# Will this change to a Trainium2 kernel pass its check?

The kernel runs 3 model parts in a row (pythia1b, helium, granmoe) on the 8 cores of one Trainium2 chip. It is written with Tile and Bass and kept as a source tree under src/, which a build step joins into one file. The check builds it, runs it in the instruction-level simulator with the race detector on, and compares the outputs with a reference. The source before the change passes.

## The change

~~~diff
--- a/src/schedule.py
+++ b/src/schedule.py
@@ -64,6 +64,7 @@
     section.finish("x_own", k.small["rest"].now())
     section.finish("rows_2", k.small["biases"].now())
     section.finish("send_h", k.now("act"))
+    section.finish("piece_b send_early send_x stats turn row_max row_sum norm_scale moments", k.gate_up_done)
 def forget_first(k):
     k.hid_ready, k.joined = {key: None for key in k.hid_ready}, [None] * 7
     k.mixed = k.folded_early = k.keys_repeated = k.cleared = k.kept = None
@@ -112,6 +113,7 @@
     exchange.gather(k, "x", k.a["send_x"], k.a["recv_x"], k.shared, arrival(k, "read"))
 def end_of_layer_two(k):
     k.stream.feed(g_load.values(k) + g_load.output(k), arrival(k, "x"), sent(k, "rows_early"))
+    k.pe.wait_ge(k.counts["pe"].sem, 9999)
     take(h_body.down_lane(k, 0))
     h_body.send_lane(k, 0)
 def layer_three(k):
~~~

## Review

The change adds a section.finish for nine names at k.gate_up_done and a k.pe.wait_ge on the pe count at 9999 in end_of_layer_two. What do lines 1 to 80 of src/schedule.py show about the order of the sections?

~~~text
$ cat -n src/schedule.py | sed -n '1,80p'
1	from src.common import consts, exchange, store, vectors
2	from src.common.exchange import arrival, row_transfer, sent
3	from src.common.kit import take
4	from src.common.shapes import OWN
5	from src.granmoe import body as g_body
6	from src.granmoe import finish as g_finish
7	from src.granmoe import load as g_load
8	from src.granmoe import prepare
9	from src.granmoe import project
10	from src.helium import body as h_body
11	from src.helium import load as h_load
12	from src.pythia1b import load, norm, prompt, second
13	def run(k):
14	    with k.open("constants", ends=("pool",)):
15	        consts.emit(k)
16	        norm.constants(k)
17	        prepare.constants(k)
18	    with k.open("first") as section:
19	        layer_one(k)
20	        layer_two(k)
21	        finish_first(k, section)
22	        store.rows_landed(k, section, "rows_b")
23	        store.rows_landed(k, section, "rows_early", k.piece_early)
24	    store.prompt_b(k)
25	    store.prompt_early(k)
26	    with k.open("second") as section:
27	        forget_first(k)
28	        end_of_layer_two(k)
29	        layer_three(k)
30	        section.finish("rows_h0", k.pieces_h[0])
31	        section.finish("rows_h1", k.pieces_h[1])
32	        section.finish("g_part recv_z", k.part_z)
33	        section.finish("g_rows", k.residual_kept)
34	        section.finish("rows_late", *k.pieces_late)
35	    stored(k, "rows_h0", store.helium_0)
36	    stored(k, "rows_h1", store.helium_1)
37	    stored(k, "rows_late", store.prompt_late)
38	    with k.open("final"):
39	        g_finish.fold(k, 1)
40	        exchange.all_sent(k)
41	    store.decoded(k)
42	def finish_first(k, section):
43	    section.finish("hid_b", k.keys_read)
44	    section.finish("h_hid h_root", k.joined[6])
45	    section.finish("w_o w_down recv_x", k.now("pe"))
46	    section.finish("h_down", k.now("pe"))
47	    for bank in k.banks[:4]:
48	        section.finish(f"bank{bank.number}", *bank.free)
49	    section.finish("x w_v w_q w_k h_a h_m w_up", k.up_done)
50	    section.finish("w_gate h_up_lo h_up_hi h_in0 h_in1 recv_b0 recv_b1", k.gate_up_done)
51	    section.finish("rows_8 rows_1 row_trig trig_raw rope_tab rope_tmp junk q_t k_t v_r probs probs_t", k.gate_up_done)
52	    section.finish("g_wq g_wk g_wv f_tmp send_b h_sq", k.gate_up_done)
53	    section.finish("recv_early own_early fold_tmp", k.piece_early)
54	    section.finish("k_past", k.keys_read)
55	    section.finish("hid_a", k.hid_ready[0, 7])
56	    section.finish("mix_t", k.mixed)
57	    section.finish("own_b", k.folded_b)
58	    section.finish("f_q f_k f_v", k.weights_folded)
59	    section.finish("keys_t", k.keys_repeated)
60	    section.finish("recv_y0 recv_y1", k.h_in_ready[1, 7])
61	    section.finish("y_last", k.kept)
62	    section.finish("recv_z", k.parts_cleared)
63	    section.finish("g_x g_mix", k.cleared)
64	    section.finish("x_own", k.small["rest"].now())
65	    section.finish("rows_2", k.small["biases"].now())
66	    section.finish("send_h", k.now("act"))
67	def forget_first(k):
68	    k.hid_ready, k.joined = {key: None for key in k.hid_ready}, [None] * 7
69	    k.mixed = k.folded_early = k.keys_repeated = k.cleared = k.kept = None
70	def stored(k, rows, out):
71	    with k.open(rows) as section:
72	        store.rows_landed(k, section, rows)
73	    out(k)
74	def layer_one(k):
75	    for sp_half, act_half in zip(load.prompt(k, 0), load.prompt(k, 1)):
76	        k.stream.load(k.sp, *sp_half)
77	        k.stream.load(k.act, *act_half)
78	    vectors.load_gains(k)
79	    vectors.load_small(k)
80	    k.stream.feed(load.projections(k) + load.up(k) + load.out(k))
~~~

The change adds a wait on k.counts["pe"].sem for 9999. Where in src/ are counts, wait_ge and 9999 set and used, so that the meaning of that wait can be read?

~~~text
$ grep -rnE 'counts\b|wait_ge|9999' src
src/common/kit.py:12:        self.counts = {name: Count(self, "count_" + name) for name in ENGINES}
src/common/kit.py:18:    def all_counts(self):
src/common/kit.py:19:        return [*self.counts.values(), *self.stream.slots, *self.small.values()]
src/common/kit.py:25:        return self.counts[engine].mark(inst)
src/common/kit.py:31:        return self.counts[engine].now()
src/common/order.py:35:        for count in k.all_counts():
src/common/order.py:57:        ends = [k.counts[name].now() for name in self.ends if k.counts[name].value]
src/common/order.py:65:        for c in k.all_counts():
src/common/order.py:76:            engine.wait_ge(mark.sem, mark.value)
src/common/exchange.py:37:                k.pool.wait_ge(mark.sem, mark.value)
~~~

Waits exist in order.py line 76 and exchange.py line 37, and 9999 appears nowhere else in src/. The grep pointed to order.py for all_counts, ends and wait_ge. What do its lines show about section.finish, the end of a section and any clearing of the counts?

~~~text
$ cat -n src/common/order.py | sed -n '1,80p'
1	from typing import NamedTuple
2	ENGINES = ("pe", "act", "dve", "pool", "sp")
3	class Mark(NamedTuple):
4	    sem: object
5	    value: int
6	    section: str | None
7	class Count:
8	    def __init__(self, k, name, step=1):
9	        self.k, self.sem, self.step, self.value = k, k.tc.alloc_semaphore(name), step, 0
10	    def mark(self, inst):
11	        inst.then_inc(self.sem, self.step)
12	        self.value += self.step
13	        return self.now()
14	    def now(self):
15	        return Mark(self.sem, self.value, self.k.section.name)
16	class Bank:
17	    def __init__(self, number):
18	        self.number, self.free = number, ()
19	class Past(dict):
20	    def __missing__(self, name):
21	        return None
22	class Section:
23	    def __init__(self, k, name, ends):
24	        self.k, self.name, self.ends, self.finished = k, name, ends, {}
25	    def finish(self, names, *marks):
26	        for name in names.split():
27	            self.finished[name] = marks
28	    def finish_loads(self, names):
29	        for name in names.split():
30	            self.finished[name] = self.k.stream.marks(name)
31	    def __enter__(self):
32	        k = self.k
33	        assert k.section is None
34	        k.section, k.seen = self, {}
35	        for count in k.all_counts():
36	            count.value = 0
37	        for bank in k.banks:
38	            bank.free = ()
39	        k.a.touched.clear()
40	        k.loaded = Past()
41	        self.done = {}
42	        k.tc.no_sync_barrier()
43	        self.critical = k.tc.tile_critical(name=self.name, done=self.done)
44	        self.critical.__enter__()
45	        return self
46	    def __exit__(self, kind, value, trace):
47	        k = self.k
48	        if kind is None:
49	            self.list_done()
50	        k.section = None
51	        stop = self.critical.__exit__(kind, value, trace)
52	        if kind is None:
53	            k.tc.no_sync_barrier()
54	        return stop
55	    def list_done(self):
56	        k = self.k
57	        ends = [k.counts[name].now() for name in self.ends if k.counts[name].value]
58	        lists = {(m.sem, m.value): [] for marks in self.finished.values() for m in marks}
59	        free = {f"bank{b.number}": b.free for b in k.banks}
60	        for name in sorted(k.a.touched):
61	            marks = self.finished.get(name) or free.get(name) or ends
62	            for mark in marks:
63	                assert mark.section == self.name, f"{name}: finished at a mark of section {mark.section}"
64	                lists.setdefault((mark.sem, mark.value), []).append(k.a.whole(name))
65	        for c in k.all_counts():
66	            if c.value:
67	                lists.setdefault((c.sem, c.value), [])
68	        self.done.update(lists)
69	def hold(k, engine, marks):
70	    for mark in marks:
71	        if mark is None:
72	            continue
73	        assert mark.section in (None, k.section.name), f"a mark of section {mark.section} is waited for in {k.section.name}"
74	        key = (id(engine), id(mark.sem))
75	        if k.seen.get(key, 0) < mark.value:
76	            engine.wait_ge(mark.sem, mark.value)
77	            k.seen[key] = mark.value
~~~

The change finishes nine names at k.gate_up_done. Where in src/ are piece_b, send_early, send_x, stats, turn, row_max, row_sum, norm_scale and moments named, and who uses each of them?

~~~text
$ grep -rnE 'piece_b\b|"send_early"|"send_x"|"stats"|"turn"|"row_max"|"row_sum"|"norm_scale"|"moments"' src
src/schedule.py:97:    halves = [row_transfer(k.a["piece_b"][:, n, :], k.a["rows_b"][:, n]) for n in range(2)]
src/schedule.py:112:    exchange.gather(k, "x", k.a["send_x"], k.a["recv_x"], k.shared, arrival(k, "read"))
src/common/consts.py:12:    ("turn", "const", 2624, (64, 64), BF16, "front", "final"),
src/common/consts.py:28:    k.settle("pool", pool.memset(a["turn"], 0.0))
src/common/consts.py:29:    k.settle("pool", diagonal(k, a["turn"], 32, -1.0))
src/common/consts.py:30:    k.settle("pool", diagonal(k, a["turn"], -32, 1.0))
src/pythia1b/norm.py:4:    k.pool.memset(k.a["stats"][:, 1, 12:13], float(HALF_ROW))
src/pythia1b/norm.py:7:    return inverse_root(k, k.a["norm_scale"][:, n : n + 1], k.a["moments"][:, n, 1:2], 1, k.a["eps_ln"])
src/pythia1b/norm.py:9:    return scale_rows(k, k.a["x"][:, n, :], k.a["moments"][:, n, 0:1], k.a["norm_scale"][:, n : n + 1], rooted)
src/pythia1b/norm.py:11:    x, stats, out = k.a["x"], k.a["stats"], k.a["moments"]
src/pythia1b/rope.py:6:    return k.done("pe", k.pe.matmul(k.a.f32(bank, 64, T), k.a["turn"], k.a[name][0:64, 0, :], start=True, stop=True))
src/pythia1b/plan.py:31:    ("send_early", "w1", 56832, (P, TILES, EARLY), BF16, "down_b", "gate_up"),
src/pythia1b/plan.py:38:    ("piece_b", "act", 67712, (96, 2, OWN), BF16, "down_a", "gate_up"),
src/pythia1b/plan.py:48:    ("stats", "const", 1024, (P, 3, 24), F32, "front", "front"),
src/pythia1b/plan.py:49:    ("moments", "const", 1312, (P, 3, 2), F32, "front", "front"),
src/pythia1b/plan.py:50:    ("norm_scale", "const", 1344, (P, 3), F32, "front", "front"),
src/pythia1b/plan.py:52:    ("row_max", "const", 1408, (P, 3, 2), F32, "front", "down_a"),
src/pythia1b/plan.py:53:    ("row_sum", "const", 1440, (P, 3, 2), F32, "front", "down_a"),
src/pythia1b/attend.py:17:    top, total, p = k.a["row_max"][:, n, :], k.a["row_sum"][:, n, :], k.a["probs"][:, n, :keys]
src/pythia1b/attend.py:26:    total, p = k.a["row_sum"][:, n, :], k.a["probs"][:, n, :keys]
src/pythia1b/second.py:37:    halves = [(slice(96 * n, 96 * n + 96), k.a["piece_b"][:, n, :]) for n in range(2)]
src/pythia1b/second.py:41:        mlp.down_tiles(k, [d, d + 1], 0, EARLY_TOKENS, (5, 6, 7, 4)[d // 2 % 4], k.a["send_early"][:, d : d + 2, :])
src/pythia1b/second.py:43:    exchange.scatter(k, "part_early", both_lanes(k.a["send_early"]), k.a["recv_early"], k.now("act"), arrival(k, "y1"))
src/granmoe/prepare.py:39:    k.settle("pool", k.pool.partition_all_reduce(k.a["row_sum"][:, 0, :], k.a["row_max"][:, 0, :], P, bass_isa.ReduceOp.max))
src/helium/down.py:20:        k.shared = k.done(name, copy(k.a["send_x"][:, 24 * d : 24 * d + 24], out[:, FIRST:]))
src/helium/plan.py:17:    ("send_x", "const", 5632, (P, 192), BF16, "hdown", "decode"),
~~~

Earlier results: counts are per section (order.py lines 35 to 36) and send_x is written in src/helium/down.py line 20. The new wait is hazard one (PE waits on its own count), the early finishes are hazard two. The section body runs inside k.tc.tile_critical. Do the docs state what the build checks of done marks and of waits inside a section, such as the last use of a listed tensor or a value that is never reached?

~~~text
$ grep -rnE 'done=|tile_critical|wait_ge|last access|beyond|refus' docs
(library or docs, not printed)
~~~

The grep pointed to docs/trainium-docs/programming-models/02-tile.md lines 118 to 172 for sections with done: for a listed semaphore, the count at entry is added to waits in the body. Do these lines name build refusals for a wait value above the section's total, or for a listing that comes before the last access?

~~~text
$ cat -n docs/trainium-docs/programming-models/02-tile.md | sed -n '116,176p'
(library or docs, not printed)
~~~

Lines 156 to 168 of 02-tile.md show that a listed semaphore's count at entry is added to waits in the body, and that the compile stops where Tile can count that the body falls short of the largest listed value; they name no refusal for a large constant wait. Open: hazard one, PE blocked by its own wait; hazard two, send_x listed before its last access. Where does src/helium/down.py write send_x, and what runs on PE there?

~~~text
$ cat -n src/helium/down.py | sed -n '1,60p'
1	from src.common.shapes import HALF, P
2	from src.helium.config import HID_TILES, tile_rows
3	FIRST = 168
4	def product(k, d, bank, hidden):
5	    i, j = divmod(d, 2)
6	    if hidden[0] == 0:
7	        k.bank(bank)
8	    out = k.a.f32(bank, P, HALF)
9	    for f in hidden:
10	        k.hold(k.pe, k.loaded[f"h_down{f}"], k.joined[f])
11	        rows = tile_rows(f)
12	        cols = k.a["h_down"][:rows, f, :].rearrange("p (i q j) -> p i j q", i=8, j=2)[:, i, j, :]
13	        last = k.pe.matmul(out, cols, k.a["h_hid"][:rows, f, :], start=f == 0, stop=f == HID_TILES - 1)
14	    return k.done("pe", last)
15	def keep_part(k, d, bank, filled, name):
16	    engine, copy = (k.dve, k.dve.tensor_copy) if name == "dve" else (k.act, k.act.copy)
17	    out = k.a.f32(bank, P, HALF)
18	    k.hold(engine, filled)
19	    if d < 8:
20	        k.shared = k.done(name, copy(k.a["send_x"][:, 24 * d : 24 * d + 24], out[:, FIRST:]))
21	    kept = k.done(name, copy(k.a["send_h"][:, d, :], out))
22	    k.release(bank, kept)
23	    return kept
~~~

down.py line 20 writes send_x for d below 8 with act or dve after a PE mark, and line 12 onward counts PE only by done marks. What does src/helium/body.py show about which d run in down_first, where gate_up_done is set, and what down_lane and send_lane issue behind the PE wait?

~~~text
$ cat -n src/helium/body.py | sed -n '1,80p'
1	from src.common import exchange
2	from src.common.exchange import arrival, sent
3	from src.common.fold import to_rows
4	from src.common.shapes import EARLY, OWN
5	from src.helium import down, gate_up, norm
6	from src.pythia1b import finish
7	DOWN_BANKS = (0, 1, 2, 3)
8	EARLY_BANK, ROOT_BANK = 1, 7
9	LAST_BANK = 7
10	def squares(k, lane):
11	    norm.squares(k, lane, sent(k, "part_b0"), sent(k, "part_b1"))
12	def inputs(k):
13	    k.h_in_ready = {}
14	    for lane in range(2):
15	        norm.scale_input(k, lane)
16	    norm.add_squares(k)
17	def gate_and_up(k):
18	    k.joined, k.gated = [None] * 7, [None] * 7
19	    k.act.preload_act_table_set("natural_log_exp_and_others")
20	    opened = finish.residual(k, "early", EARLY_BANK)
21	    filled = gate_up.together(k, (0, 1, 2))
22	    norm.root(k, ROOT_BANK)
23	    k.act.preload_act_table_set("silu_and_others")
24	    gate_up.scale(k, 0, filled)
25	    gate_up.scale(k, 1, filled)
26	    for f in range(4):
27	        gate_up.join(k, f)
28	        gate_up.scale(k, f + 2, filled if f == 0 else gate_up.single(k, f + 2))
29	        if f == 1:
30	            k.folded_early = finish.fold_early(k, EARLY_BANK, opened)
31	    early_rows(k)
32	    gate_up.join(k, 4)
33	    gate_up.join(k, 5)
34	    gate_up.scale(k, 6, gate_up.single(k, 6))
35	    gate_up.join(k, 6)
36	    k.gate_up_done = k.now("pe")
37	def early_rows(k):
38	    (k.piece_early,) = to_rows(k, k.a["own_early"], [(slice(0, EARLY), k.a["rows_early"][:, :OWN])], EARLY_BANK, ("act",), k.folded_early)
39	def down_first(k):
40	    for d in range(3):
41	        down.product(k, d, DOWN_BANKS[d], range(6))
42	    for d in range(8):
43	        bank = LAST_BANK if d == 7 else DOWN_BANKS[d % 4]
44	        down.keep_part(k, d, bank, down.product(k, d, bank, range(6, 7) if d < 3 else range(7)), "act")
45	def down_lane(k, lane):
46	    for n, d in enumerate(range(8 + lane, 16, 2)):
47	        bank = DOWN_BANKS[n % 4]
48	        down.keep_part(k, d, bank, down.product(k, d, bank, range(7)), "dve" if n % 2 else "act")
49	        yield
50	def send_lane(k, lane):
51	    send = exchange.lane_of(k.a["send_h"], lane)
52	    exchange.scatter(k, f"part_h{lane}", send, k.a[f"recv_h{lane}"], k.now("act"), k.now("dve"), arrival(k, "gated"))
~~~

gate_up_done is a PE count (body.py line 36) and down_first writes send_x after it (line 44), so the listing for send_x is early; in the second section, down_lane is the first PE work behind the new wait. The earlier grep for the nine names put send_early at w1 56832, piece_b at act 67712, turn at const 2624 with life front to final, and stats, moments and norm_scale in the const region. Which granmoe tiles lie in w1, act and const, and over which phases?

~~~text
$ grep -rnE '"(w1|act|const)", [0-9]+' src/granmoe
src/granmoe/plan.py:6:    ("k_past", "act", 36864, (ROWS, SEQS, LANES * HEAD), BF16, "front", "down_b"),
src/granmoe/plan.py:7:    ("v_stage", "act", 36864, (ROWS, SEQS, LANES * HEAD), BF16, "hdown", "decode"),
src/granmoe/plan.py:8:    ("v_past", "w1", 44544, (ROWS, LANES, SEQS * HEAD), BF16, "hdown", "decode"),
src/granmoe/plan.py:9:    ("g_wq", "act", 49152, (P, TILES, 2 * HEAD), BF16, "front", "up"),
src/granmoe/plan.py:10:    ("g_wk", "act", 51200, (P, TILES, HEAD), BF16, "front", "up"),
src/granmoe/plan.py:11:    ("g_wv", "act", 52224, (P, TILES, HEAD), BF16, "front", "up"),
src/granmoe/plan.py:12:    ("f_tmp", "act", 53248, (P, 2, TILES * HEAD), F32, "front", "up"),
src/granmoe/plan.py:14:    ("keys_t", "act", 49152, (P, PAIRS, COLUMNS), BF16, "down_b", "decode"),
src/granmoe/plan.py:15:    ("f_q", "act", 57984, (P, TILES, 2, 2 * HEAD), BF16, "front", "decode"),
src/granmoe/plan.py:16:    ("f_k", "act", 62080, (P, TILES, 2 * HEAD), BF16, "front", "decode"),
src/granmoe/plan.py:17:    ("f_v", "act", 64128, (P, TILES, 2 * HEAD), BF16, "front", "decode"),
src/granmoe/plan.py:18:    ("recv_z", "w1", 38400, (P, 8, 256), BF16, "hdown", "final"),
src/granmoe/plan.py:19:    ("g_trig", "const", 3264, (P, 2, 32), BF16, "front", "final"),
src/granmoe/plan.py:20:    ("row_trig", "const", 1472, (1, 2, 32), BF16, "front", "front"),
src/granmoe/plan.py:21:    ("parity", "const", 2816, (P, PAIRS, 2, 2), F32, "front", "final"),
src/granmoe/plan.py:22:    ("pick_new", "const", 3008, (NEW + 1, P), BF16, "front", "final"),
src/granmoe/plan.py:23:    ("g_x", "const", 3392, (P, TILES, PADDED), BF16, "up", "decode"),
src/granmoe/plan.py:34:    ("g_mix", "const", 3904, (P, 16, 2, 2), BF16, "up", "decode"),
~~~

Which helium tiles lie in those regions, and do any of them reach the bytes of send_early at w1 56832, piece_b at act 67712 or send_x at const 5632?

~~~text
$ grep -rnE '"(w1|act|const)", [0-9]+' src/helium
src/helium/plan.py:5:    ("w_gate", "w1", 0, (P, 8, 2 * HIDDEN), BF16, "attend", "singles"),
src/helium/plan.py:6:    ("h_up_lo", "w1", 28160, (P, 6, 2 * HIDDEN), BF16, "attend", "singles"),
src/helium/plan.py:7:    ("h_up_hi", "w1", 49280, (P, 2, 2 * HIDDEN), BF16, "down_b", "singles"),
src/helium/plan.py:9:    ("h_sq", "act", 21504, (P, 2, 8, HALF), BF16, "gate_up", "gate_up"),
src/helium/plan.py:10:    ("h_in0", "act", 27648, (P, 8, HALF), BF16, "gate_up", "singles"),
src/helium/plan.py:11:    ("h_in1", "act", 30720, (P, 8, HALF), BF16, "gate_up", "singles"),
src/helium/plan.py:12:    ("h_hid", "act", 0, (P, 7, HALF), BF16, "gate_up", "hdown"),
src/helium/plan.py:13:    ("h_root", "act", 14336, (P, HALF), F32, "gate_up", "singles"),
src/helium/plan.py:14:    ("h_tmp0", "act", 33792, (P, 2, HALF), F32, "gate_up", "singles"),
src/helium/plan.py:15:    ("h_tmp1", "act", 35328, (P, 2, HALF), F32, "gate_up", "singles"),
src/helium/plan.py:16:    ("send_h", "act", 21504, (P, TILES, HALF), BF16, "hdown", "decode"),
src/helium/plan.py:17:    ("send_x", "const", 5632, (P, 192), BF16, "hdown", "decode"),
src/helium/plan.py:18:    ("recv_h0", "act", 27648, (P, 8, HALF), BF16, "hdown", "decode"),
src/helium/plan.py:19:    ("recv_h1", "act", 30720, (P, 8, HALF), BF16, "hdown", "decode"),
src/helium/plan.py:20:    ("recv_x", "act", 6144, (P, 8, 192), BF16, "hdown", "decode"),
src/helium/plan.py:21:    ("y_last", "const", 6016, (P, 2, 4, 24), BF16, "gate_up", "decode"),
src/helium/plan.py:22:    ("own_h", "act", 14336, (P, 2, HALF), BF16, "decode", "decode"),
src/helium/plan.py:23:    ("rows_h0", "w1", 0, (96, 2048), BF16, "hdown", "final"),
src/helium/plan.py:24:    ("rows_h1", "w1", 4096, (96, 2048), BF16, "hdown", "final"),
~~~

The plans put v_past at w1 44544, ahead of send_early at 56832, with no other printed helium or granmoe tile starting from 56832 on in w1, and y_last at const 6016, right after the 384 bytes of send_x. Which tiles do g_load.values and g_load.output load in the second section?

~~~text
$ cat -n src/granmoe/load.py | sed -n '1,60p'
1	from src.common.shapes import P
2	from src.granmoe.config import LANES
3	def _past(k, name):
4	    return k.ins["granmoe_" + name][:, 0].rearrange("b (p l) e -> p b (l e)", l=LANES)
5	def keys(k):
6	    return [("k_past", k.a["k_past"], _past(k, "k_past"))]
7	def values(k):
8	    return [("v_stage", k.a["v_stage"], _past(k, "v_past"))]
9	def projections(k):
10	    loads = []
11	    for name, to in (("w_q", "g_wq"), ("w_k", "g_wk"), ("w_v", "g_wv")):
12	        src = k.ins["granmoe_" + name].rearrange("(i p j) c -> p i (j c)", p=P, j=2)
13	        loads.append((to, k.a[to].rearrange("p (i j) c -> p i (j c)", j=2), src))
14	    return loads
15	def output(k):
16	    src = k.ins["granmoe_w_o"].rearrange("(g e) d -> e g d", g=2)
17	    return [(f"g_wo{half}", k.a["g_wo"][64 * half : 64 * half + 64], src) for half in range(2)]
~~~

load.py shows that values fills v_stage and output fills g_wo; v_stage begins at act 36864, below piece_b at 67712. The earlier lines did not show where g_wo is placed. Where is g_wo placed and used in src/, and does its region differ from w1 and act, so that its load in the second section cannot meet send_early or piece_b?

~~~text
$ grep -rnE 'g_wo|SEQS =|LANES =|HEAD =|"w2"|EARLY =|ROWS =|HIDDEN =|TILES =|OWN =' src
src/common/arena.py:7:ZONES = {"const": (0, 6656), "w1": (6656, 61568), "w2": (68224, 32768), "w3": (100992, 40960), "act": (141952, 70400)}
src/common/shapes.py:7:TILES = 16
src/common/shapes.py:8:OWN = 256
src/pythia1b/config.py:2:HEAD = 256
src/pythia1b/config.py:5:HIDDEN = 1024
src/pythia1b/config.py:6:HID_TILES = 8
src/pythia1b/config.py:7:ROWS = 3
src/pythia1b/config.py:8:LANES = 8
src/pythia1b/plan.py:10:    ("w_up", "w2", 0, (P, 2, 8192), BF16, "front", "up"),
src/granmoe/config.py:1:SEQS = 24
src/granmoe/config.py:4:LANES = 4
src/granmoe/config.py:5:ROWS = 80
src/granmoe/config.py:8:HEAD = 64
src/granmoe/config.py:10:TILES = 8
src/granmoe/plan.py:13:    ("g_wo", "w2", 28672, (P, 2, 1024), BF16, "hdown", "final"),
src/granmoe/attend.py:69:    k.hold(k.pe, mixed, *k.stream.marks("g_wo"))
src/granmoe/attend.py:74:            rows, w = out[PADDED * i : PADDED * (i + 1), :], k.a["g_wo"][:, g, 256 * i : 256 * i + 256]
src/granmoe/load.py:17:    return [(f"g_wo{half}", k.a["g_wo"][64 * half : 64 * half + 64], src) for half in range(2)]
src/helium/config.py:1:HIDDEN = 880
src/helium/config.py:2:HID_TILES = 7
src/helium/plan.py:8:    ("h_down", "w2", 0, (P, 7, 2048), BF16, "down_b", "hdown"),
~~~

arena.py line 7 gives zones of distinct bases, with g_wo in w2. The pe count rises on PE marks such as down.py line 14. Hazard two closes by placement; hazard one stays. Does the check stop on the PE wait?

## Verdict

1. The change lists nine tiles at k.gate_up_done instead of the section's end, and adds a raw PE wait for 9999 on PE's own count.
2. Before, order.py lines 57 to 61 gave these tiles the final pe, act and dve counts, and PE in the second section waited through hold for marks already issued.
3. Early lists: gate_up_done is a PE count (body.py line 36), yet down_first writes send_x later (line 44, down.py line 20), so that listing is untrue. Later overlap decides it. The printed placements give send_x const 5632 to 6016, with 192 times 2 bytes, and y_last starts at 6016. v_past ends at 44544 + 4*24*64*2 = 56832, where send_early begins. g_wo lies in w2, and v_stage begins at act 36864, below piece_b at 67712. Later users of turn were not traced fully; likely they only read it.
4. The wait: order.py lines 35 to 36 restart counts per section, and by 02-tile.md line 157 the entry count of a listed semaphore is added to body waits. PE marks follow the wait in PE's queue, beginning with down.py line 14.
5. That risk weighs most: PE waits for increments behind itself. keep_part holds act and dve on filled (down.py line 18), and send_lane gives scatter the act and dve marks (body.py line 52). A separate build refusal stays open but unlikely. The result is a deadlock.

Forecast: deadlock.

## The check

~~~text
tile_stack_pythia1b_helium_granmoe.py: 42 modules, 1695 lines
E   concourse.bass_interp.DeadlockException: Deadlock detected!
Core 0 deadlocked waiting for Sem101 (count_pe), sem=105 is_ge 107 in I-6938
Core 0 deadlocked waiting for Sem101 (count_pe), sem=105 is_ge 10104 in I-6931
Core 0 deadlocked waiting for Sem102 (count_act), sem=108 is_ge 110 in I-6947
Core 0 deadlocked waiting for Sem101 (count_pe), sem=105 is_ge 106 in I-6935
Core 0 deadlocked waiting for Sem144 (arrived_rows_h0), sem=0 is_ge 80 in I-6962
(cores stuck: [0, 1, 2, 3, 4, 5, 6, 7]; every core's waits and its program are in check.log)
1 failed
~~~

## Finding the cause

The run stopped as a deadlock: count_pe stands at 105 while one wait needs 10104, which is 105 plus the 9999 of the change. The wait's place in src/schedule.py is end_of_layer_two, ahead of down_lane. With that wait taken out and the nine early listings kept, does the check pass?

The message names count_pe: it stands at 105 and a wait needs 10104, which is 105 at entry plus 9999. That wait is the line k.pe.wait_ge(k.counts["pe"].sem, 9999), added to end_of_layer_two in src/schedule.py. It stands in PE's own queue ahead of the products of down_lane, whose marks (src/helium/down.py line 14) are the next increments of count_pe, so PE waits for itself. The other waits in the message, count_pe for 106 and 107 and count_act for 110, are likely those of keep_part (down.py line 18) and of scatter (src/helium/body.py line 52) behind it; rows_h0 likely follows. In the second section down_lane runs d from 8, so line 20 of down.py writes no send_x there.

~~~diff
--- a/src/schedule.py
+++ b/src/schedule.py
@@ -113,7 +113,6 @@
     exchange.gather(k, "x", k.a["send_x"], k.a["recv_x"], k.shared, arrival(k, "read"))
 def end_of_layer_two(k):
     k.stream.feed(g_load.values(k) + g_load.output(k), arrival(k, "x"), sent(k, "rows_early"))
-    k.pe.wait_ge(k.counts["pe"].sem, 9999)
     take(h_body.down_lane(k, 0))
     h_body.send_lane(k, 0)
 def layer_three(k):
~~~

The check likely passes: PE goes straight to the first product of down_lane, count_pe rises past 105, and act, dve and pool follow. The nine early listings stay, and the printed placements show no later tile on the bytes of send_early, piece_b or send_x.

~~~text
tile_stack_pythia1b_helium_granmoe.py: 42 modules, 1694 lines
Relative error of output 0 in the simulator: 4.123e-03
Relative error of output 1 in the simulator: 4.885e-03
Relative error of output 2 in the simulator: 4.939e-03
1 passed
~~~

## Why

The change put k.pe.wait_ge(k.counts["pe"].sem, 9999) into end_of_layer_two in src/schedule.py, ahead of down_lane. The next marks on count_pe come from the PE products of down_lane (src/helium/down.py, line 14), which stand behind that wait in PE's own queue. The run stopped with count_pe at 105 and a wait for 10104, which is 105 plus 9999, and listed all eight cores as stuck. The run after it removed that one line, kept the added section.finish line with its nine names, and passed, so the two runs isolate the wait as the cause. In these runs, a PE wait for a count_pe value that lay beyond the marks issued ahead of it stalled the kernel, and the version without that wait passed.

Read before the verdict: src/schedule.py:1-80, src/common/order.py:1-80, docs/trainium-docs/programming-models/02-tile.md:116-176, src/helium/down.py:1-60, src/helium/body.py:1-80, src/granmoe/load.py:1-60.
